# Will this change to a Trainium2 kernel pass its check?

The kernel runs 3 model parts in a row (internvit, dcn, santa) on the 8 cores of one Trainium2 chip. It is written with Tile and Bass and kept as a source tree under src/, which a build step joins into one file. The check builds it, runs it in the instruction-level simulator with the race detector on, and compares the outputs with a reference. The source before the change passes.

## The change

~~~diff
--- a/src/common/consts.py
+++ b/src/common/consts.py
@@ -2,16 +2,19 @@
 from src.common.kinds import ALU, BF16, F32, P
 DIMS = (512, 1024)
 def buffers(first, last):
-    out = [Buf("identity", [P, P], BF16, first, last), Buf("eps", [P, 2], F32, first, last), Buf("ones", [1, P], BF16, first, last)]
+    out = [Buf("identity", [P, P], BF16, first, last), Buf("eps", [P, 2], F32, first, last), Buf("ones", [2, P], BF16, first, last)]
+    out += [Buf("minus_second", [P, 1], F32, first, last)]
     return out + [Buf(f"mean{d}", [P, P], BF16, first, last) for d in DIMS]
 class Consts:
     def __init__(self, nc, sb):
         self.identity, self.eps, self.ones = sb["identity"], sb["eps"], sb["ones"]
+        self.minus_second = sb["minus_second"]
         nc.gpsimd.memset(self.ones[:], 1.0)
         nc.gpsimd.memset(self.identity[:], 0.0)
         nc.gpsimd.affine_select(
             out=self.identity[:], in_=self.identity[:], compare_op=ALU.not_equal, fill=1.0, base=0, pattern=[[-1, P]], channel_multiplier=1
         )
+        nc.vector.tensor_scalar(self.minus_second[:], self.identity[:, 1:2], -1.0, None, ALU.mult)
         nc.vector.memset(self.eps[:, 0:1], 1e-6)
         nc.vector.memset(self.eps[:, 1:2], 1e-5)
         self.mean = {d: sb[f"mean{d}"] for d in DIMS}
--- a/src/common/exchange.py
+++ b/src/common/exchange.py
@@ -1,6 +1,8 @@
 from contextlib import contextmanager
 from src.common.rank import CORES, GROUP
 from src.common.routes import Route, arms
+def pieces(chunks):
+    return range(chunks // 2), range(chunks // 2, chunks)
 class Exchange:
     def __init__(self, tc):
         self.tc, self.cc, self.left = tc, None, None
@@ -26,6 +28,10 @@
         self.cc.wait_inc(sem, inc, acquire=[out])
     def gather(self, out, mine, pattern="R p f -> S p R f"):
         self._broadcast(out, mine, repeat=pattern)
+    def gather_piece(self, out, mine, piece):
+        at = pieces(mine.shape[1])[piece]
+        chunks = slice(at.start, at.stop)
+        self.gather(out[:, :, chunks, :], mine[:, chunks, :], "R p c t -> S p R c t")
     def scatter(self, out, mine, pattern="R p S f -> S p R f"):
         self._broadcast(out, mine, rearrange=pattern)
     def swap(self, landing, mine, slots=False):
--- a/src/common/spread.py
+++ b/src/common/spread.py
@@ -1,7 +1,8 @@
-def split(env, parts, rows):
-    env.nc.vector.tensor_copy(parts[:, 0], rows)
-    env.nc.vector.tensor_sub(parts[:, 1], rows, parts[:, 0])
+from src.common.kinds import ALU
+PARTS = 2
+def split(env, parts, rows, scratch):
+    env.nc.vector.tensor_copy(scratch, rows)
+    env.nc.vector.scalar_tensor_tensor(parts, scratch, env.consts.minus_second[:PARTS], rows, ALU.mult, ALU.add)
 def spread(env, out, parts):
-    for i, part in enumerate(parts):
-        env.nc.tensor.matmul(out, env.consts.ones[:], part, start=i == 0, stop=i == 1)
+    env.nc.tensor.matmul(out, env.consts.ones[:], parts, start=True, stop=True)
 
--- a/src/dcn/first.py
+++ b/src/dcn/first.py
@@ -1,6 +1,6 @@
 from src.common import evac
+from src.common.exchange import pieces
 from src.common.kinds import ALU, ds
-from src.common.matmul import accumulate
 def fold(env, name):
     for i in (0, 1):
         top = env.sb[f"{name}_{i}"]
@@ -17,23 +17,19 @@
     return ap.rearrange("p (q h) t -> p q (h t)", h=2)
 def bias_plus_one(env):
     env.nc.vector.tensor_scalar(env.sb["dcn_bc0p1"][:], env.vectors.cols("dcn_b_c0"), 1.0, None, ALU.add)
-def columns(env, weight, m, ring):
-    nc, sb = env.nc, env.sb
-    ps = ring.next([128, 8, 64])
-    first = accumulate(nc, ps[:], [(env.stream.chunk(weight, c)[:, m * 128 : (m + 1) * 128], sb["dcn_xT"][:, :, c, :]) for c in range(8)])
-    if m == 0:
-        env.order.mark(weight, first)
-    return ps
-def deep(env, ring):
-    for m in (0, 1):
-        ps = columns(env, "dcn_wd1", m, ring)
-        for out in for_both(env, "dcn_hid1", m):
-            evac.relu(env.nc, "act", out, by_pairs(ps[:]), env.vectors.col("dcn_b_d1", m))
-def cross(env, ring):
-    nc, sb = env.nc, env.sb
-    for m in (0, 1):
-        ps = columns(env, "dcn_wc0", m, ring)
-        for out in for_both(env, "dcn_x1", m):
-            bias, own = sb["dcn_bc0p1"][:, m : m + 1], by_pairs(sb["dcn_own"][:, m])
-            nc.vector.scalar_tensor_tensor(out, by_pairs(ps[:]), bias, own, ALU.add, ALU.mult)
+class Columns:
+    def __init__(self, env, weight, m, ring):
+        self.env, self.weight, self.m, self.ps = env, weight, m, ring.next([128, 8, 64])
+    def multiply(self, piece):
+        for c in pieces(8)[piece]:
+            lhsT = self.env.stream.chunk(self.weight, c)[:, self.m * 128 : (self.m + 1) * 128]
+            self.env.nc.tensor.matmul(self.ps[:], lhsT, self.env.sb["dcn_xT"][:, :, c, :], start=c == 0, stop=c == 7)
+def deep(env, group):
+    for out in for_both(env, "dcn_hid1", group.m):
+        evac.relu(env.nc, "act", out, by_pairs(group.ps[:]), env.vectors.col("dcn_b_d1", group.m))
+def cross(env, group):
+    sb, m = env.sb, group.m
+    for out in for_both(env, "dcn_x1", m):
+        bias, own = sb["dcn_bc0p1"][:, m : m + 1], by_pairs(sb["dcn_own"][:, m])
+        env.nc.vector.scalar_tensor_tensor(out, by_pairs(group.ps[:]), bias, own, ALU.add, ALU.mult)
 
--- a/src/dcn/flow.py
+++ b/src/dcn/flow.py
@@ -6,11 +6,15 @@
 from src.santa.config import MINE
 def columns(env):
     ring, sb = env.banks.ring("dcn"), env.sb
+    groups = {w: [first.Columns(env, w, m, ring) for m in (0, 1)] for w in ("dcn_wd1", "dcn_wc0")}
+    for group in groups["dcn_wd1"] + groups["dcn_wc0"]:
+        group.multiply(0)
     first.own_columns(env)
-    first.deep(env, ring)
-    env.exchange.scatter(sb["dcn_hid1r"][:], sb["dcn_hid1"][:])
-    first.cross(env, ring)
-    env.exchange.scatter(sb["dcn_x1r"][:], sb["dcn_x1"][:])
+    for w, empty, name in (("dcn_wd1", first.deep, "hid1"), ("dcn_wc0", first.cross, "x1")):
+        for group in groups[w]:
+            group.multiply(1)
+            empty(env, group)
+        env.exchange.scatter(sb[f"dcn_{name}r"][:], sb[f"dcn_{name}"][:])
     back.finish_second(env)
     y0 = results.FirstHalfOfY0(env)
     for q in (0, 1):
--- a/src/internvit/back.py
+++ b/src/internvit/back.py
@@ -6,23 +6,23 @@
 def first_half(env):
     banks = env.banks.ids("iv_mlp")
     second, up = Project(env, 1, env.banks.ring("iv_second")), mlp.Up(env, 0, banks)
-    up.multiply(0)
-    up.multiply(1)
+    for m in range(4):
+        up.multiply(m, 0)
+    up.multiply(0, 1)
     up.spread(banks[4:6])
-    for m in (0, 1):
-        up.norm(m)
-    for m in (2, 3):
-        up.multiply(m)
+    up.norm(0)
+    for m in (1, 2, 3):
+        up.multiply(m, 1)
         up.norm(m)
     second.project(0)
     second.project(1)
-    second.send()
+    second.x1()
     env.stream.enter("iv_down0", depth=8, after=["iv_xgall1"], upto="sa_wup_7")
-    mlp.down(env, 0, banks[5:] + banks[:1], range(0, 2))
+    mlp.down(env, 0, banks[5:] + banks[:3], range(0, 4))
     second.mean()
-    mlp.down(env, 0, banks[1:3], range(2, 4))
+    mlp.down(env, 0, (banks[3], banks[5]), range(4, 6))
     second.variance()
-    mlp.down(env, 0, banks[3:5] + banks[:3], range(4, 8))
+    mlp.down(env, 0, banks[:2], range(6, 8), ("dve", "dve"))
     send_part(env, 0)
     second.keep()
 def second_half(env):
@@ -36,7 +36,8 @@
     for m in range(4):
         up.norm(m)
     finish.scale(env, 0, finish.total(env, 0, env.banks.ring("iv_small")))
-    env.exchange.gather(env.sb["dcn_xT"][:], env.sb["iv_yT0"][:], "R p c t -> S p R c t")
+    for piece in (0, 1):
+        env.exchange.gather_piece(env.sb["dcn_xT"][:], env.sb["iv_yT0"][:], piece)
     mlp.down(env, 1, banks)
     send_part(env, 1)
     warm.keep(env, banks[2], 5, env.sb["iv_hid1_0"][:])
--- a/src/internvit/front.py
+++ b/src/internvit/front.py
@@ -5,12 +5,12 @@
     def __init__(self, env, half, ring):
         self.env, self.half, self.ring, self.ps = env, half, ring, []
     def project(self, part):
+        sb, half = self.env.sb, self.half
         self.ps.append(self.ring.next([128, 4, 64]))
-        proj.project(self.env, self.half, self.ps[part], part)
-    def send(self):
-        sb, half = self.env.sb, self.half
-        self.env.exchange.gather(sb[f"iv_xgall{half}"][:], sb[f"iv_xg{half}"][:], "R p c t -> S p R c t")
-        proj.keep(self.env, half, self.ps, "xb", "x1")
+        proj.project(self.env, half, self.ps[part], part)
+        self.env.exchange.gather_piece(sb[f"iv_xgall{half}"][:], sb[f"iv_xg{half}"][:], part)
+    def x1(self):
+        proj.keep(self.env, self.half, self.ps, "xb", "x1")
     def mean(self):
         self.statistics = proj.Statistics(self.env, self.half, self.ring)
         self.statistics.mean()
@@ -70,8 +70,7 @@
         env.stream.enter("iv_attend0", depth=8, after=["iv_mixr0"], upto="dcn_wd3_2")
     else:
         env.stream.enter("iv_up0", depth=8, after=["iv_mixr1"], upto="sa_wup_4")
-def send_first(env, first):
-    first.send()
+def load_behind_first(env):
     env.stream.enter("iv_attend0", depth=8, after=["iv_xgall0"], upto="dcn_wd3_5")
 def attention(env, units, steps, folds):
     first = Project(env, 0, units)
@@ -81,7 +80,7 @@
         17: [lambda: send_mix(env, 0)],
         20: [lambda: proj.residual(env, 0, units)],
         22: [lambda: first.project(0)],
-        23: [lambda: first.project(1), lambda: send_first(env, first)],
+        23: [lambda: first.project(1), first.x1, lambda: load_behind_first(env)],
         25: [first.mean],
         27: [first.variance],
         28: [first.keep, lambda: proj.residual(env, 1, units)],
--- a/src/internvit/mlp.py
+++ b/src/internvit/mlp.py
@@ -1,6 +1,6 @@
 from src.common import evac
 from src.common.kinds import ALU
-from src.common.matmul import accumulate
+from src.common.exchange import pieces
 from src.common.pipeline import Group
 from src.common.spread import spread
 from src.internvit.config import CHUNKS
@@ -11,28 +11,29 @@
     def __init__(self, env, half, banks):
         self.env, self.half = env, half
         self.ps = [env.banks.take(b, [128, 512]) for b in banks[:4]]
-    def multiply(self, m):
-        xg = self.env.sb[f"iv_xgall{self.half}"]
-        cols = slice(m * 128, (m + 1) * 128)
-        accumulate(self.env.nc, self.ps[m][:], [(self.env.stream.chunk("iv_wup", c)[:, cols], xg[:, :, c, :]) for c in range(CHUNKS)])
+    def multiply(self, m, part=None):
+        xg, cols = self.env.sb[f"iv_xgall{self.half}"], slice(m * 128, (m + 1) * 128)
+        for c in range(CHUNKS) if part is None else pieces(CHUNKS)[part]:
+            lhsT = self.env.stream.chunk("iv_wup", c)[:, cols]
+            self.env.nc.tensor.matmul(self.ps[m][:], lhsT, xg[:, :, c, :], start=c == 0, stop=c == CHUNKS - 1)
     def spread(self, banks):
         env = self.env
         for k, (name, bank) in enumerate(zip(("iv_mean", "iv_inv_m"), banks)):
             ps = env.banks.take(bank, [128, 8, 64])
-            spread(env, ps[:], [env.sb[f"iv_stats{self.half}"][:, :, i, k, :] for i in (0, 1)])
+            spread(env, ps[:], env.sb[f"iv_stats{self.half}"][:, :, k, :])
             env.nc.scalar.copy(env.sb[name][:], ps[:].rearrange("p r t -> p (r t)"))
     def norm(self, m):
         sb, pre = self.env.sb, self.env.sb[f"iv_pre{m % 2}"][:]
         self.env.nc.vector.scalar_tensor_tensor(pre, sb["iv_mean"][:], sb["iv_coef"][:, m, 0:1], self.ps[m][:], ALU.mult, ALU.add)
         self.env.nc.vector.tensor_mul(pre, pre, sb["iv_inv_m"][:])
         evac.gelu(self.env, sb[f"iv_hid{self.half}_{m}"][:], pre, sb["iv_coef"][:, m, 1:2])
-def down(env, half, banks, chunks=range(CHUNKS)):
+def down(env, half, banks, chunks=range(CHUNKS), engines=("dve", "act")):
     nc, sb = env.nc, env.sb
     part, groups = sb[f"iv_part{half}"], []
     hid = [sb[f"iv_hid{half}_{k}"][:] for k in range(4)]
     for n in chunks:
         pairs = [(env.stream.chunk("iv_wdown", k)[:, n * 128 : (n + 1) * 128], hid[k]) for k in range(4)]
-        engine, out = "act" if n % 2 else "dve", part[:, :, n, :]
+        engine, out = engines[n % 2], part[:, :, n, :]
         def empty(ps, engine=engine, out=out):
             return evac.copy(nc, engine, out, ps.rearrange("p (s t) -> p s t", t=64))
         groups.append(Group([128, 512], [(ALL, pairs)], engine, empty, part[:]))
--- a/src/internvit/plan.py
+++ b/src/internvit/plan.py
@@ -61,9 +61,9 @@
     out += halves("iv_x1", [128, 8, 64], BF16, proj, normed)
     out += halves("iv_c", [128, 8, 64], BF16, proj, normed)
     out += halves("iv_sq", [128, 8, 64], BF16, proj, normed)
-    out += halves("iv_row", [1, 3, 64], F32, proj, normed)
-    out += halves("iv_parts", [1, 2, 2, 64], BF16, proj, down)
-    out += halves("iv_stats", [1, 8, 2, 2, 64], BF16, ("iv_values", "iv_proj1"), up)
+    out += halves("iv_row", [2, 3, 64], F32, proj, normed)
+    out += halves("iv_parts", [2, 2, 2, 64], BF16, proj, down)
+    out += halves("iv_stats", [2, 8, 2, 64], BF16, ("iv_values", "iv_proj1"), up)
     out += halves("iv_xg", [128, 8, 64], BF16, proj, down)
     out += halves("iv_xgall", [128, 8, 8, 64], BF16, ("iv_values", "iv_proj1"), up)
     for m in range(4):
--- a/src/internvit/proj.py
+++ b/src/internvit/proj.py
@@ -1,7 +1,7 @@
 from src.common.kinds import ALU, BF16, repeat
 from src.common.matmul import accumulate
 from src.common.norms import rstd
-from src.common.spread import split
+from src.common.spread import PARTS, split
 from src.common.tokens import OWN
 from src.common.transpose import turn
 from src.internvit.config import CHUNKS, EPS
@@ -47,8 +47,8 @@
     def variance(self):
         env, sb, half = self.env, self.env.sb, self.half
         self._mean(1, self.sq)
-        env.nc.scalar.copy(self.row[:, 0], self.ps[0:1, 0, :])
-        rstd(env, self.row[:, 1], self.ps[0:1, 1, :], EPS, self.row[:, 2])
-        split(env, self.parts, self.row[:, 0:2])
-        env.exchange.gather(sb[f"iv_stats{half}"][:], self.parts, "R p i k t -> S p R i k t")
+        env.nc.scalar.copy(self.row[:, 0], self.ps[0:PARTS, 0, :])
+        rstd(env, self.row[:, 1], self.ps[0:PARTS, 1, :], EPS, self.row[:, 2])
+        split(env, self.parts[:, 0], self.row[:, 0:2], self.parts[:, 1])
+        env.exchange.gather(sb[f"iv_stats{half}"][:], self.parts[:, 0], "R p k t -> S p R k t")
 
--- a/src/santa/norm.py
+++ b/src/santa/norm.py
@@ -1,6 +1,6 @@
 from src.common import halves
 from src.common.kinds import repeat
-from src.common.spread import split, spread
+from src.common.spread import PARTS, split, spread
 from src.dcn.norm import sides
 from src.santa.config import EPS, HALF, MINE, OWN, PAIR
 def tokens(env, chunks=slice(None)):
@@ -29,7 +29,7 @@
             out = self.squares[:].rearrange("p s t -> p (s t)")
             self.nc.tensor.matmul(out, self.weights, self.sb["sa_sq"][:, m, :], start=m == 0, stop=m == HALF - 1)
         for i, ps in enumerate((self.means, self.squares)):
-            self.nc.scalar.copy(stats[:, i, :], ps[0:1].rearrange("p s t -> p (s t)"))
+            self.nc.scalar.copy(stats[:, i, :], ps[0:PARTS].rearrange("p s t -> p (s t)"))
     def send(self):
         self.env.exchange.gather(self.sb["sa_statsr"][:], self.sb["sa_stats"][:], "R p k t -> S p R k t")
 class Spread:
@@ -39,10 +39,10 @@
     def combine(self):
         mine, other = (self.sb["sa_statsr"][:, h::2].rearrange("p q k t -> p k q t") for h in (0, 1))
         halves.combine(self.env, self.rows[:, 0], self.rows[:, 1], self.sb["sa_scratch"][:], mine, other, EPS)
-        split(self.env, self.parts[:], self.rows[:])
+        split(self.env, self.parts[:, 0], self.rows[:], self.parts[:, 1])
     def spread(self, ring):
         ps = ring.next([128, 2, 4, PAIR])
-        spread(self.env, ps[:].rearrange("p k q t -> p (k q t)"), [self.parts[:, i].rearrange("p k q t -> p (k q t)") for i in (0, 1)])
+        spread(self.env, ps[:].rearrange("p k q t -> p (k q t)"), self.parts[:, 0].rearrange("p k q t -> p (k q t)"))
         self.nc.vector.tensor_copy(self.sb["sa_inv"][:], ps[:, 0])
         self.nc.vector.tensor_copy(self.sb["sa_total"][:], ps[:, 1])
 
--- a/src/santa/plan.py
+++ b/src/santa/plan.py
@@ -15,11 +15,11 @@
         Buf("sa_hall", [128, 8, 8, 50], BF16, "dcn_deep2", "sa_up"),
         Buf("sa_c", [128, 8, 48], BF16, "sa_norm", "sa_norm"),
         Buf("sa_sq", [128, 8, 48], BF16, "sa_norm", "sa_norm"),
-        Buf("sa_stats", [1, 2, 48], F32, "sa_norm", "sa_finish"),
-        Buf("sa_statsr", [1, 8, 2, 48], F32, "dcn_deep2", "sa_up"),
-        Buf("sa_scratch", [1, 2, 4, 48], F32, "sa_norm", "sa_up"),
-        Buf("sa_rows", [1, 2, 4, 48], F32, "sa_norm", "sa_up"),
-        Buf("sa_rows_parts", [1, 2, 2, 4, 48], BF16, "sa_norm", "sa_up"),
+        Buf("sa_stats", [2, 2, 48], F32, "sa_norm", "sa_finish"),
+        Buf("sa_statsr", [2, 8, 2, 48], F32, "dcn_deep2", "sa_up"),
+        Buf("sa_scratch", [2, 2, 4, 48], F32, "sa_norm", "sa_up"),
+        Buf("sa_rows", [2, 2, 4, 48], F32, "sa_norm", "sa_up"),
+        Buf("sa_rows_parts", [2, 2, 2, 4, 48], BF16, "sa_norm", "sa_up"),
         Buf("sa_total", [128, 4, 48], F32, "sa_up", "sa_up"),
         Buf("sa_inv", [128, 4, 48], F32, "sa_up", "sa_up"),
         Buf("sa_coef", [128, 8, 2], F32, "sa_up", "sa_up"),
--- a/src/schedule.py
+++ b/src/schedule.py
@@ -52,12 +52,12 @@
 def layers(env):
     sb, meet = env.sb, env.exchange.open
     units, steps = front.keys_and_values(env)
-    with meet([sb[n][:] for n in ("iv_mixr0", "iv_xgall0", "iv_stats0", "iv_mixr1")], 4, "first"):
+    with meet([sb[n][:] for n in ("iv_mixr0", "iv_xgall0", "iv_stats0", "iv_mixr1")], 5, "first"):
         folds = [lambda: dcn_first.fold(env, "dcn_wd1"), lambda: dcn_first.fold(env, "dcn_wc0"), lambda: dcn_first.bias_plus_one(env)]
         front.attention(env, units, steps, folds)
-    with meet([sb[n][:] for n in ("iv_xgall1", "iv_stats1", "iv_recv0")], 3, "second"):
+    with meet([sb[n][:] for n in ("iv_xgall1", "iv_stats1", "iv_recv0")], 4, "second"):
         back.first_half(env)
-    with meet([sb[n][:] for n in ("dcn_xT", "iv_recv1", "dcn_hid1r", "dcn_x1r")], 4, "third"):
+    with meet([sb[n][:] for n in ("dcn_xT", "iv_recv1", "dcn_hid1r", "dcn_x1r")], 5, "third"):
         back.second_half(env)
         y0 = dcn_flow.columns(env)
     env.order.mark("third left", env.exchange.left)
~~~

## Review

The change splits gathers into two pieces, replaces the hi/lo row split by a two-partition form, and reorders bank use in the MLP. How does Exchange open a context, count messages and wait on its semaphore?

~~~text
$ cat -n src/common/exchange.py | sed -n '1,70p'
1	from contextlib import contextmanager
2	from src.common.rank import CORES, GROUP
3	from src.common.routes import Route, arms
4	class Exchange:
5	    def __init__(self, tc):
6	        self.tc, self.cc, self.left = tc, None, None
7	    @contextmanager
8	    def open(self, landing, transfers, stream):
9	        with self.tc.collective(replica_groups=GROUP, shared_outs=landing, sems=transfers + 1, stream=stream) as self.cc:
10	            self.used, self.sources, self.counted = 0, [], 0
11	            yield
12	            assert self.used == transfers, (self.used, transfers)
13	            if len(self.sources) > self.counted:
14	                self.leave()
15	    def leave(self):
16	        new, self.counted = self.sources[self.counted :], len(self.sources)
17	        inc = len(new) * self.tc.nc.gpsimd.remote_dma_broadcast_local_sem_inc
18	        self.left = self.cc.wait_inc(self.cc.sems[0], inc, acquire_for_writing=new, block_collective=True)
19	    def next_sem(self):
20	        self.used += 1
21	        return self.cc.sems[self.used]
22	    def _broadcast(self, out, mine, **form):
23	        sem = self.next_sem()
24	        inc = self.cc.remote_dma_broadcast_einops(out, mine, remote_sem=sem, local_sem=self.cc.sems[0], **form)
25	        self.sources.append(mine)
26	        self.cc.wait_inc(sem, inc, acquire=[out])
27	    def gather(self, out, mine, pattern="R p f -> S p R f"):
28	        self._broadcast(out, mine, repeat=pattern)
29	    def scatter(self, out, mine, pattern="R p S f -> S p R f"):
30	        self._broadcast(out, mine, rearrange=pattern)
31	    def swap(self, landing, mine, slots=False):
32	        sem = self.next_sem()
33	        for arm, rank in arms(self.tc):
34	            to, out = Route(arm, rank ^ 1), landing[:, rank % 2, :] if slots else landing
35	            self.cc.remote_dma(out, mine, remote_sem=sem, pid=to.pid, routing_id=to.routing_id, dma_engine_mask=to.engines)
36	            self.cc.wait_inc(sem, Route(arm, rank, rank ^ 1).engines.bit_count(), acquire=[landing])
37	    def send_to_zero(self, pieces, whole):
38	        sem = self.next_sem()
39	        for arm, rank in arms(self.tc):
40	            to = Route(arm, 0)
41	            for out, mine in pieces(rank):
42	                self.cc.remote_dma(out, mine, remote_sem=sem, pid=to.pid, routing_id=to.routing_id, dma_engine_mask=to.engines)
43	            if rank == 0:
44	                arrivals = [Route(arm, 0, sender).engines.bit_count() * len(list(pieces(sender))) for sender in range(CORES)]
45	                self.cc.wait_inc(sem, sum(arrivals), acquire=[whole])
~~~

Exchange takes transfers + 1 semaphores; each gather or scatter takes one remote semaphore and makes one wait on it. The hazards opened are: remote semaphore supply, PSUM bank reuse, partition counts. The changed first half of the MLP is in back.py: what banks, stream entries and order of statements does the whole file hold before the change?

~~~text
$ cat -n src/internvit/back.py | sed -n '1,60p'
1	from src.common import warm
2	from src.internvit import finish, mlp
3	from src.internvit.front import Project
4	def send_part(env, half):
5	    env.exchange.scatter(env.sb[f"iv_recv{half}"][:], env.sb[f"iv_part{half}"][:].rearrange("p s n t -> p s (n t)"))
6	def first_half(env):
7	    banks = env.banks.ids("iv_mlp")
8	    second, up = Project(env, 1, env.banks.ring("iv_second")), mlp.Up(env, 0, banks)
9	    up.multiply(0)
10	    up.multiply(1)
11	    up.spread(banks[4:6])
12	    for m in (0, 1):
13	        up.norm(m)
14	    for m in (2, 3):
15	        up.multiply(m)
16	        up.norm(m)
17	    second.project(0)
18	    second.project(1)
19	    second.send()
20	    env.stream.enter("iv_down0", depth=8, after=["iv_xgall1"], upto="sa_wup_7")
21	    mlp.down(env, 0, banks[5:] + banks[:1], range(0, 2))
22	    second.mean()
23	    mlp.down(env, 0, banks[1:3], range(2, 4))
24	    second.variance()
25	    mlp.down(env, 0, banks[3:5] + banks[:3], range(4, 8))
26	    send_part(env, 0)
27	    second.keep()
28	def second_half(env):
29	    banks = env.banks.ids("iv_mlp")
30	    up = mlp.Up(env, 1, banks[1:])
31	    up.multiply(0)
32	    up.multiply(1)
33	    up.spread((banks[5], banks[0]))
34	    up.multiply(2)
35	    up.multiply(3)
36	    for m in range(4):
37	        up.norm(m)
38	    finish.scale(env, 0, finish.total(env, 0, env.banks.ring("iv_small")))
39	    env.exchange.gather(env.sb["dcn_xT"][:], env.sb["iv_yT0"][:], "R p c t -> S p R c t")
40	    mlp.down(env, 1, banks)
41	    send_part(env, 1)
42	    warm.keep(env, banks[2], 5, env.sb["iv_hid1_0"][:])
43	def finish_second(env):
44	    finish.scale(env, 1, finish.total(env, 1, env.banks.ring("y0_1")))
~~~

The rotating banks of iv_mlp and dcn matter, since four column groups are now held open at once: where does src/ define the banks, their rings, take and next?

~~~text
$ grep -rnE 'iv_mlp|iv_second|iv_small|ring\(|\.ids\(|class Banks|class Ring|def (take|next|ring|ids)|"dcn"' src
src/internvit/front.py:25:    turns, mms = env.banks.ring("iv_turned"), env.banks.ring("iv_qkv")
src/internvit/front.py:26:    warm.keep(env, env.banks.ids("iv_warm")[0], 14, env.sb["iv_x1"][:, 0:512])
src/internvit/front.py:28:    units.plain = env.banks.ring("iv_early_scores")
src/internvit/front.py:64:        units.plain = env.banks.ring("iv_scores")
src/internvit/front.py:96:    warm.keep(env, env.banks.ids("iv_warm")[0], 5, env.sb["iv_mixT"][:, 0])
src/internvit/plan.py:11:    "iv_mlp": (0, 1, 2, 3, 4, 5),
src/internvit/plan.py:12:    "iv_small": (6, 7),
src/internvit/plan.py:13:    "iv_second": (6, 7, 4),
src/internvit/scores.py:16:        self.plain, self.shifted, self.mixed = (env.banks.ring(f"iv_{use}") for use in ("scores", "shifted", "mixed"))
src/internvit/scores.py:57:    def next(self, shape, dtype=F32):
src/internvit/back.py:7:    banks = env.banks.ids("iv_mlp")
src/internvit/back.py:8:    second, up = Project(env, 1, env.banks.ring("iv_second")), mlp.Up(env, 0, banks)
src/internvit/back.py:29:    banks = env.banks.ids("iv_mlp")
src/internvit/back.py:38:    finish.scale(env, 0, finish.total(env, 0, env.banks.ring("iv_small")))
src/internvit/back.py:44:    finish.scale(env, 1, finish.total(env, 1, env.banks.ring("y0_1")))
src/schedule.py:46:        (0, "dcn", dcn_config.VECTORS),
src/schedule.py:47:        (1, "dcn", dcn_config.MORE_VECTORS),
src/dcn/flow.py:8:    ring, sb = env.banks.ring("dcn"), env.sb
src/dcn/flow.py:21:    ring, norm = env.banks.ring("dcn"), Norm(env, env.banks.ring("dcn_small"))
src/dcn/plan.py:3:BANKS = {"dcn": (0, 1, 2, 3, 4, 5), "dcn_small": (6, 7), "y1": (3,)}
src/common/banks.py:3:class Banks:
src/common/banks.py:9:    def take(self, bank, shape, dtype=F32):
src/common/banks.py:16:    def ids(self, use):
src/common/banks.py:18:    def ring(self, use):
src/common/banks.py:20:class Ring:
src/common/banks.py:23:    def next(self, shape, dtype=F32):
src/common/exchange.py:19:    def next_sem(self):
src/results.py:15:        self.env, self.ring, self.turned = env, env.banks.ring("y0_0"), []
src/results.py:26:    env.nc.scalar.copy(Y1.mine(env), Y1.turn(env, env.banks.ring("y1"), env.sb["dcn_y1"]))
src/results.py:29:    env.nc.scalar.copy(Y0[1].mine(env), Y0[1].turn(env, env.banks.ring("y0_1"), env.sb["iv_yT1"]))
src/results.py:41:    env.nc.vector.tensor_copy(rows.mine(env), rows.turn(env, env.banks.ring("y2"), env.sb[f"sa_yT{half}"]))
src/santa/flow.py:14:    statistics = norm.Statistics(env, env.banks.ring("sa_small"))
src/santa/flow.py:34:    sb, banks = env.sb, env.banks.ids("sa_up")
src/santa/flow.py:35:    warm.keep(env, env.banks.ids("sa_warm")[0], 16, sb["sa_wup_0"][:, 0, 0:512])
src/santa/flow.py:38:    spread.spread(env.banks.ring("sa_spread"))
src/santa/flow.py:44:        mlp.down(env, half, env.banks.ids("sa_down"))
src/santa/flow.py:46:    warm.keep(env, env.banks.ids("sa_warm")[0], 8, sb["sa_wdown_0"][:, 0, 0:512])
src/santa/flow.py:47:    ring = env.banks.ring("sa_total")
src/santa/flow.py:51:        warm.keep(env, env.banks.ids("sa_warm")[0], 5 * (1 - half), sb["sa_wdown_0"][:, 0, 0:512])
~~~

Banks iv_mlp are 0 to 5 and iv_second are 6, 7, 4, so statistics sits on bank 4. How does banks.py hand out a bank that is taken again?

~~~text
$ cat -n src/common/banks.py | sed -n '1,40p'
1	from src.common.kinds import F32, size_of
2	BANK_BYTES, COUNT = 2048, 8
3	class Banks:
4	    def __init__(self, pool, *plans):
5	        self.pool, self.taken = pool, 0
6	        self.plan = {use: ids for plan in plans for use, ids in plan.items()}
7	        assert len(self.plan) == sum(map(len, plans)), "two uses of one name"
8	        assert all(0 <= i < COUNT for ids in self.plan.values() for i in ids)
9	    def take(self, bank, shape, dtype=F32):
10	        n = size_of(dtype)
11	        for d in shape[1:]:
12	            n *= d
13	        assert n <= BANK_BYTES
14	        self.taken += 1
15	        return self.pool.tile(list(shape), dtype, name=f"bank{bank}_{self.taken}", tag=f"bank{bank}", offset=bank * BANK_BYTES)
16	    def ids(self, use):
17	        return self.plan[use]
18	    def ring(self, use):
19	        return Ring(self, self.plan[use])
20	class Ring:
21	    def __init__(self, banks, ids):
22	        self.banks, self.ids, self.turn = banks, ids, 0
23	    def next(self, shape, dtype=F32):
24	        bank = self.ids[self.turn % len(self.ids)]
25	        self.turn += 1
26	        return self.banks.take(bank, shape, dtype)
~~~

The change drops the mark of dcn_wd1 and dcn_wc0. Where does src/ set and use order marks, stream entries and their after lists?

~~~text
$ grep -rnE 'order\.|\.mark\(|class Order|stream\.enter|after=|class Stream|def chunk|def enter|upto' src
src/internvit/front.py:70:        env.stream.enter("iv_attend0", depth=8, after=["iv_mixr0"], upto="dcn_wd3_2")
src/internvit/front.py:72:        env.stream.enter("iv_up0", depth=8, after=["iv_mixr1"], upto="sa_wup_4")
src/internvit/front.py:75:    env.stream.enter("iv_attend0", depth=8, after=["iv_xgall0"], upto="dcn_wd3_5")
src/internvit/back.py:20:    env.stream.enter("iv_down0", depth=8, after=["iv_xgall1"], upto="sa_wup_7")
src/schedule.py:41:    env.stream.enter("load", depth=8, upto="dcn_wc1_15")
src/schedule.py:63:    env.order.mark("third left", env.exchange.left)
src/dcn/first.py:25:        env.order.mark(weight, first)
src/dcn/flow.py:22:    env.stream.enter("dcn_deep2", depth=8, behind="third left", upto="sa_wdown_3")
src/dcn/rest.py:5:def chunk(env, out, weight, x, biases, m):
src/common/stream.py:18:class Stream:
src/common/stream.py:27:    def chunk(self, name, c):
src/common/stream.py:30:    def enter(self, stage, depth=1, behind=None, after=(), upto=None):
src/common/stream.py:32:        n = next((i for i, name in enumerate(names) if name == upto or plan.at[plan.born[name]] > plan.at[stage]), len(names))
src/common/stream.py:40:                self.env.order.hold(section, behind)
src/common/order.py:3:class Order:
src/results.py:33:def store_far(env, name, out, after=()):
src/santa/flow.py:13:    env.stream.enter("sa_norm", depth=8, after=["sa_hall"])
src/build.py:187:        order.append(name)
~~~

Dcn holds four PSUM groups open across own_columns. In what order does flow.py take banks from the dcn ring, and where does finish_second come?

~~~text
$ cat -n src/dcn/flow.py | sed -n '1,60p'
1	from src import results
2	from src.dcn import first, rest
3	from src.dcn.norm import Norm
4	from src.internvit import back
5	from src.santa import norm as santa
6	from src.santa.config import MINE
7	def columns(env):
8	    ring, sb = env.banks.ring("dcn"), env.sb
9	    first.own_columns(env)
10	    first.deep(env, ring)
11	    env.exchange.scatter(sb["dcn_hid1r"][:], sb["dcn_hid1"][:])
12	    first.cross(env, ring)
13	    env.exchange.scatter(sb["dcn_x1r"][:], sb["dcn_x1"][:])
14	    back.finish_second(env)
15	    y0 = results.FirstHalfOfY0(env)
16	    for q in (0, 1):
17	        y0.turn()
18	        y0.copy(q)
19	    return y0
20	def tokens(env):
21	    ring, norm = env.banks.ring("dcn"), Norm(env, env.banks.ring("dcn_small"))
22	    env.stream.enter("dcn_deep2", depth=8, behind="third left", upto="sa_wdown_3")
23	    rest.deep2(env, ring)
24	    results.send_second_half_of_y0(env)
25	    rest.cross1(env, ring, norm)
26	    deep = rest.deep3(env, ring, {0: [norm.statistics, norm.gain]})
27	    results.store_far(env, "y0_1", env.outs[0], ["dcn_statsr"])
28	    santa.prepare(env)
29	    norm.inverse(MINE)
30	    norm.scale(MINE)
31	    return norm, deep
~~~

Each column group takes a full bank of 8 x 64 x 4 = 2048 bytes, so four groups take dcn banks 0 to 3. The projection is split so that each part sends its own chunks. Does proj.project write exactly the chunks of that part into iv_xg before gather_piece reads them?

~~~text
$ cat -n src/internvit/proj.py | sed -n '1,55p'
1	from src.common.kinds import ALU, BF16, repeat
2	from src.common.matmul import accumulate
3	from src.common.norms import rstd
4	from src.common.spread import split
5	from src.common.tokens import OWN
6	from src.common.transpose import turn
7	from src.internvit.config import CHUNKS, EPS
8	def scaled_biases(env):
9	    nc, sb, vec = env.nc, env.sb, env.vectors
10	    nc.vector.tensor_mul(sb["iv_lsb_a"][:], vec.cols("internvit_ls_a"), vec.cols("internvit_b_o"))
11	    nc.vector.tensor_mul(sb["iv_lsb_m"][:], vec.cols("internvit_ls_m"), vec.cols("internvit_b_down"))
12	    nc.vector.tensor_mul(sb["iv_lsg"][:], vec.cols("internvit_ls_a"), vec.cols("internvit_g_m"))
13	def residual(env, half, ring):
14	    nc, sb = env.nc, env.sb
15	    ps = ring.next([128, CHUNKS, OWN], BF16)
16	    for c in range(CHUNKS):
17	        turn(env, ps[:, c, :], sb["iv_own"][:, half, c * 128 : (c + 1) * 128])
18	    xb = sb[f"iv_xb{half}"][:]
19	    nc.vector.tensor_add(xb, ps[:], repeat(sb["iv_lsb_a"][:], 2, OWN))
20	    nc.vector.tensor_mul(sb[f"iv_xbg{half}"][:], xb, env.vectors.spread("internvit_g_m", OWN))
21	    nc.vector.tensor_add(sb[f"iv_xbb{half}"][:], xb, repeat(sb["iv_lsb_m"][:], 2, OWN))
22	def project(env, half, ps, part):
23	    chunks = range(part * CHUNKS // 2, (part + 1) * CHUNKS // 2)
24	    for m in chunks:
25	        pairs = [(env.stream.chunk("iv_wo", r)[:, m * 128 : (m + 1) * 128], env.sb[f"iv_mixr{half}"][:, r, :]) for r in range(8)]
26	        accumulate(env.nc, ps[:, m - chunks.start, :], pairs)
27	    add_scaled(env, env.sb["iv_lsg"][:], ps, env.sb[f"iv_xbg{half}"], env.sb[f"iv_xg{half}"], chunks)
28	def keep(env, half, parts, x, out):
29	    n = CHUNKS // 2
30	    for i, ps in enumerate(parts):
31	        add_scaled(env, env.vectors.cols("internvit_ls_a"), ps, env.sb[f"iv_{x}{half}"], env.sb[f"iv_{out}{half}"], range(i * n, (i + 1) * n))
32	def add_scaled(env, gain, ps, x, out, chunks):
33	    for i, m in enumerate(chunks):
34	        env.nc.vector.scalar_tensor_tensor(out[:, m, :], ps[:, i, :], gain[:, m : m + 1], x[:, m, :], ALU.mult, ALU.add)
35	class Statistics:
36	    def __init__(self, env, half, ring):
37	        self.env, self.half, self.ps = env, half, ring.next([128, 2, OWN])
38	        self.x1, self.c, self.sq, self.row, self.parts = (env.sb[f"iv_{n}{half}"][:] for n in ("x1", "c", "sq", "row", "parts"))
39	        self.weights = env.consts.mean[CHUNKS * 128][:]
40	    def _mean(self, i, x):
41	        for c in range(CHUNKS):
42	            self.env.nc.tensor.matmul(self.ps[:, i, :], self.weights, x[:, c, :], start=c == 0, stop=c == CHUNKS - 1)
43	    def mean(self):
44	        self._mean(0, self.x1)
45	        self.env.nc.vector.tensor_sub(self.c, self.x1, repeat(self.ps[:, 0, :], 1, CHUNKS))
46	        self.env.nc.vector.tensor_mul(self.sq, self.c, self.c)
47	    def variance(self):
48	        env, sb, half = self.env, self.env.sb, self.half
49	        self._mean(1, self.sq)
50	        env.nc.scalar.copy(self.row[:, 0], self.ps[0:1, 0, :])
51	        rstd(env, self.row[:, 1], self.ps[0:1, 1, :], EPS, self.row[:, 2])
52	        split(env, self.parts, self.row[:, 0:2])
53	        env.exchange.gather(sb[f"iv_stats{half}"][:], self.parts, "R p i k t -> S p R i k t")
~~~

Order marks were set for dcn_wd1 and dcn_wc0 in columns. How does order.py consume a mark, and does a name without a mark fail?

~~~text
$ cat -n src/common/order.py | sed -n '1,50p'
1	from concourse import mybir
2	SYNC = mybir.DependencyInfo(mybir.DependencyClass.Sync, mybir.DependencyReason.DATA)
3	class Order:
4	    def __init__(self, tc):
5	        self.tc, self.marks = tc, {}
6	    def mark(self, name, inst):
7	        self.marks[name] = inst.ins
8	    def hold(self, inst, name):
9	        self.tc.add_manual_dep(inst, self.marks[name].name, SYNC, reason=f"held behind {name}")
~~~

Only the name third left is used for a hold and it is still marked in schedule.py line 63, so the dropped marks are closed. The ones constant and the row buffers of internvit and santa grew from one partition to two. Do any lines of src/ that use consts, eps, rstd or combine fix one partition, and which files define these helpers?

~~~text
$ grep -rnE 'consts\.(ones|eps|mean|identity)|def (rstd|combine|split|spread|one|send_part)|rstd\(|halves\.combine|sa_stats\b|sa_rows|sa_scratch|\[0:1\]|\[:1\]|\[0:1,' src
src/internvit/proj.py:39:        self.weights = env.consts.mean[CHUNKS * 128][:]
src/internvit/proj.py:50:        env.nc.scalar.copy(self.row[:, 0], self.ps[0:1, 0, :])
src/internvit/proj.py:51:        rstd(env, self.row[:, 1], self.ps[0:1, 1, :], EPS, self.row[:, 2])
src/internvit/norm_in.py:15:    rstd(env, inv[:, 0:1], mv[:, 1:2], EPS, inv[:, 1:2])
src/internvit/norm_in.py:48:    def spread(self):
src/internvit/mlp.py:18:    def spread(self, banks):
src/internvit/finish.py:7:    pairs = [(env.consts.identity[:], env.sb[f"iv_recv{half}"][:, r, :]) for r in range(8)]
src/internvit/scores.py:29:            self.nc.tensor.matmul(ps[:, i, :], self.sb[f"iv_max{UNITS[u][1]}"][:, i, :], self.env.consts.identity[:], start=True, stop=True)
src/internvit/back.py:4:def send_part(env, half):
src/internvit/back.py:21:    mlp.down(env, 0, banks[5:] + banks[:1], range(0, 2))
src/internvit/qkv.py:12:def one(env, name, width):
src/internvit/qkv.py:14:    return env.consts.identity[:, i : i + 1].broadcast_to([128, width])
src/dcn/norm.py:25:            nc.tensor.matmul(out, self.env.consts.mean[FIRST * 128][:], sb["dcn_x2"][:, m, :], start=m == 0, stop=m == FIRST - 1)
src/dcn/norm.py:38:        nc, sb, weights = self.nc, self.sb, self.env.consts.mean[MINE * 128][:]
src/dcn/norm.py:59:        halves.combine(self.env, view("dcn_inv")[:, :, tokens], total, scratch, mine, other, EPS)
src/common/transpose.py:3:    return env.nc.tensor.transpose(out, in_, env.consts.identity[:n, :n])
src/common/halves.py:3:def combine(env, inv, total, scratch, mine, other, eps):
src/common/halves.py:9:    rstd(env, inv, b, eps, a)
src/common/warm.py:6:        env.nc.tensor.matmul(ps[:], env.consts.identity[:], moving, start=True, stop=True)
src/common/spread.py:1:def split(env, parts, rows):
src/common/spread.py:4:def spread(env, out, parts):
src/common/spread.py:6:        env.nc.tensor.matmul(out, env.consts.ones[:], part, start=i == 0, stop=i == 1)
src/common/vectors.py:24:        env.nc.tensor.transpose(ps[:], env.sb[f"vec_rows{page}"][:], env.consts.identity[:])
src/common/vectors.py:33:    def spread(self, name, width):
src/common/vectors.py:37:        one = self.env.consts.identity[:, start + c : start + c + 1]
src/common/norms.py:8:def rstd(env, out, var, eps, scratch):
src/common/norms.py:11:    nc.scalar.activation(scratch, var, ACT.Ln, bias=env.consts.eps_for(eps)[: var.shape[0]])
src/santa/norm.py:19:        self.weights = env.consts.mean[HALF * 128][:]
src/santa/norm.py:27:        stats = self.sb["sa_stats"]
src/santa/norm.py:32:            self.nc.scalar.copy(stats[:, i, :], ps[0:1].rearrange("p s t -> p (s t)"))
src/santa/norm.py:34:        self.env.exchange.gather(self.sb["sa_statsr"][:], self.sb["sa_stats"][:], "R p k t -> S p R k t")
src/santa/norm.py:38:        self.rows, self.parts = self.sb["sa_rows"], self.sb["sa_rows_parts"]
src/santa/norm.py:39:    def combine(self):
src/santa/norm.py:41:        halves.combine(self.env, self.rows[:, 0], self.rows[:, 1], self.sb["sa_scratch"][:], mine, other, EPS)
src/santa/norm.py:43:    def spread(self, ring):
src/santa/plan.py:18:        Buf("sa_stats", [1, 2, 48], F32, "sa_norm", "sa_finish"),
src/santa/plan.py:20:        Buf("sa_scratch", [1, 2, 4, 48], F32, "sa_norm", "sa_up"),
src/santa/plan.py:21:        Buf("sa_rows", [1, 2, 4, 48], F32, "sa_norm", "sa_up"),
src/santa/plan.py:22:        Buf("sa_rows_parts", [1, 2, 2, 4, 48], BF16, "sa_norm", "sa_up"),
src/santa/finish.py:11:        nc.tensor.matmul(flat, env.consts.identity[:], sb[f"sa_recv{half}"][:, r, :], start=False, stop=r == 7)
~~~

The eps bias is cut by var.shape[0] in norms.py line 11, so two partitions pass. The list shows no ones user besides spread.py line 6. The last down section now gives both of its groups to dve: do the counts of pipeline.py survive two dve groups in a row?

~~~text
$ cat -n src/common/pipeline.py | sed -n '1,80p'
1	class Group:
2	    def __init__(self, shape, parts, engine, evacuate, out, cook=None, cooked=()):
3	        self.shape, self.parts, self.engine, self.evacuate, self.out = shape, parts, engine, evacuate, out
4	        self.cook, self.cooked = cook, cooked
5	class Pipeline:
6	    def __init__(self, env):
7	        self.env = env
8	        self.made = env.tc.alloc_semaphore("groups_made")
9	        self.cooked = env.tc.alloc_semaphore("groups_cooked")
10	        self.empty = {e: env.tc.alloc_semaphore(f"groups_emptied_{e}") for e in ("act", "dve")}
11	    def run(self, name, groups, banks, reads, act_reads=(), dve_reads=()):
12	        nc, made, empty, done = self.env.nc, self.made, self.empty, {}
13	        engines = {"act": nc.scalar, "dve": nc.vector}
14	        counts, last, cooked = {"act": 0, "dve": 0}, [], 0
15	        tiles = [self.env.banks.take(b, groups[0].shape) for b in banks[: len(groups)]]
16	        with self.env.tc.tile_critical(name=name, done=done):
17	            for i, g in enumerate(groups):
18	                ps = tiles[i % len(tiles)]
19	                if i >= len(tiles):
20	                    nc.tensor.wait_ge(*last[i - len(tiles)])
21	                mixed = len({str(view) for view, _ in g.parts}) < len(g.parts)
22	                for n, (view, pairs) in enumerate(g.parts):
23	                    for j, (lhsT, rhs) in enumerate(pairs):
24	                        start = j == 0 and not (mixed and n)
25	                        mm = nc.tensor.matmul(ps[view], lhsT, rhs, start=start, stop=j == len(pairs) - 1, skip_group_check=mixed)
26	                mm.then_inc(made, 1)
27	                engines["dve" if g.cook else g.engine].wait_ge(made, i + 1)
28	                counts[g.engine] += 1
29	                if g.cook:
30	                    counts["dve"] += 1
31	                    cooked += 2
32	                    start, off, end = g.cook
33	                    start(ps[:]).then_inc(self.cooked, 1)
34	                    nc.vector.wait_ge(self.cooked, cooked - 1)
35	                    off(ps[:]).then_inc(empty["dve"], 1)
36	                    nc.vector.wait_ge(empty["dve"], counts["dve"])
37	                    end(ps[:]).then_inc(self.cooked, 1)
38	                    nc.scalar.wait_ge(self.cooked, cooked)
39	                    last.append((empty["dve"], counts["dve"]))
40	                else:
41	                    last.append((empty[g.engine], counts[g.engine]))
42	                g.evacuate(ps[:]).then_inc(empty[g.engine], 1)
43	                done.setdefault((empty[g.engine], counts[g.engine]), []).extend([g.out, *g.cooked])
44	            done.setdefault((made, len(groups)), []).extend(reads)
45	            if cooked:
46	                done.setdefault((self.cooked, cooked), []).extend(dve_reads)
47	            for i, t in enumerate(tiles):
48	                done.setdefault(last[range(i, len(groups), len(tiles))[-1]], []).append(t[:])
49	            done.get((empty["act"], counts["act"]), []).extend(act_reads)
~~~

The pipeline restarts its counts at 0 in each section and maps each count to finished tiles; two dve groups leave the act count at 0. The three down sections of the changed first_half hand banks and engines to the pipeline. How does mlp.py pass the banks into the pipeline, and which tiles does it name as read or written?

~~~text
$ cat -n src/internvit/mlp.py | sed -n '1,50p'
1	from src.common import evac
2	from src.common.kinds import ALU
3	from src.common.matmul import accumulate
4	from src.common.pipeline import Group
5	from src.common.spread import spread
6	from src.internvit.config import CHUNKS
7	ALL = slice(None)
8	def weights(env, name):
9	    return [env.sb[f"{name}_{i}"][:] for i in range(4)]
10	class Up:
11	    def __init__(self, env, half, banks):
12	        self.env, self.half = env, half
13	        self.ps = [env.banks.take(b, [128, 512]) for b in banks[:4]]
14	    def multiply(self, m):
15	        xg = self.env.sb[f"iv_xgall{self.half}"]
16	        cols = slice(m * 128, (m + 1) * 128)
17	        accumulate(self.env.nc, self.ps[m][:], [(self.env.stream.chunk("iv_wup", c)[:, cols], xg[:, :, c, :]) for c in range(CHUNKS)])
18	    def spread(self, banks):
19	        env = self.env
20	        for k, (name, bank) in enumerate(zip(("iv_mean", "iv_inv_m"), banks)):
21	            ps = env.banks.take(bank, [128, 8, 64])
22	            spread(env, ps[:], [env.sb[f"iv_stats{self.half}"][:, :, i, k, :] for i in (0, 1)])
23	            env.nc.scalar.copy(env.sb[name][:], ps[:].rearrange("p r t -> p (r t)"))
24	    def norm(self, m):
25	        sb, pre = self.env.sb, self.env.sb[f"iv_pre{m % 2}"][:]
26	        self.env.nc.vector.scalar_tensor_tensor(pre, sb["iv_mean"][:], sb["iv_coef"][:, m, 0:1], self.ps[m][:], ALU.mult, ALU.add)
27	        self.env.nc.vector.tensor_mul(pre, pre, sb["iv_inv_m"][:])
28	        evac.gelu(self.env, sb[f"iv_hid{self.half}_{m}"][:], pre, sb["iv_coef"][:, m, 1:2])
29	def down(env, half, banks, chunks=range(CHUNKS)):
30	    nc, sb = env.nc, env.sb
31	    part, groups = sb[f"iv_part{half}"], []
32	    hid = [sb[f"iv_hid{half}_{k}"][:] for k in range(4)]
33	    for n in chunks:
34	        pairs = [(env.stream.chunk("iv_wdown", k)[:, n * 128 : (n + 1) * 128], hid[k]) for k in range(4)]
35	        engine, out = "act" if n % 2 else "dve", part[:, :, n, :]
36	        def empty(ps, engine=engine, out=out):
37	            return evac.copy(nc, engine, out, ps.rearrange("p (s t) -> p s t", t=64))
38	        groups.append(Group([128, 512], [(ALL, pairs)], engine, empty, part[:]))
39	    env.pipeline.run(f"iv_down{half}_{chunks.start}", groups, banks, weights(env, "iv_wdown") + hid)
~~~

Those lines do not show how tile_critical settles done or how section semaphores are cleared, so that stays open. Does the changed kernel pass the check?

## Verdict

1. The change halves the xg and dcn_xT gathers, moves the row split to two partitions, and reorders PSUM groups.
2. Exchange gave one slot per send. Now project, lines 22 to 27 of proj.py, writes just its four chunks before gather_piece sends them; each piece has its own slot and acquire. The totals rise by one in three collectives, as declared.
3. PSUM: Up holds banks 0 to 3, spread 4 and 5, projections 6 and 7, statistics 4; down now uses 5, 0, 1, 2, then 3, 5, then 0, 1. The four dcn groups have full banks 0 to 3, emptied before finish_second.
4. Values: minus_second is 0 and -1, so partition 0 holds the rounded row, partition 1 the remainder; a two-row ones matmul sums them. rstd cuts eps by var.shape[0].
5. The dropped marks have no reader: hold is given just "third left".
6. Open: the allocator's check of the semaphore slots, arena placement changes with buffer sizes, the broadcast's encoding of two partitions, and how tile_critical settles done when the last section has dve alone. The last weighs most; DVE counts still cover both groups, and earlier Act writes likely keep their own waits. It likely passes.

Forecast: passes.

## The check

~~~text
tile_stack_internvit_dcn_santa.py: 52 modules, 1681 lines
Relative error of output 0 in the simulator: 2.886e-03
Relative error of output 1 in the simulator: 4.900e-03
Relative error of output 2 in the simulator: 5.467e-03
1 passed
~~~

## What the pass rests on

The changed kernel passed with relative errors of at most 5.467e-03. The reordered down sections step around bank 4, which the second half's statistics hold from mean to variance. Does the build still order the kernel when the section between these two takes bank 4?

The second down section takes banks[3] and banks[5], skipping bank 4. iv_second is (6, 7, 4), so Statistics takes bank 4 as its third tile in mean and writes and reads it again in variance, after that section. With banks[4] in place of banks[5], the new tile must wait for the statistics tile's release, while variance stands behind the section on PE in the traced order. Each likely waits for the other, so Tile's scheduler should find no order and stop at the build.

~~~diff
--- a/src/internvit/back.py
+++ b/src/internvit/back.py
@@ -20,7 +20,7 @@
     env.stream.enter("iv_down0", depth=8, after=["iv_xgall1"], upto="sa_wup_7")
     mlp.down(env, 0, banks[5:] + banks[:3], range(0, 4))
     second.mean()
-    mlp.down(env, 0, (banks[3], banks[5]), range(4, 6))
+    mlp.down(env, 0, (banks[3], banks[4]), range(4, 6))
     second.variance()
     mlp.down(env, 0, banks[:2], range(6, 8), ("dve", "dve"))
     send_part(env, 0)
~~~

The build should fail before any core runs: Tile's scheduler likely reports a deadlock on a tile slot or release, naming a bank4 tile that waits for the statistics tile.

~~~text
tile_stack_internvit_dcn_santa.py: 52 modules, 1681 lines
E   concourse.bass_interp.DeadlockException: Deadlock detected!
E   Tile sa_wdown_1_1827 (needed by I-9576, InstRemoteWaitInc from src/common/stream.py:38) is waiting for a slot of tag 'sa_wdown_1' (without tag= or offset=, a tile's tag is its name) of pool 'arena' (bufs=1); live tiles on the bytes of that tag's free slots: iv_inv_m_1281, iv_pre0_1283.
E   Tile bank4_111_1466 (needed by I-9509, InstRemoteWaitInc from src/common/pipeline.py:16) is waiting for a slot of tag 'bank4' of pool 'banks' (bufs=1); all of that tag's slots are held by bank4_109_1450.
E   If the tiles on a line above must be live at the same time, raise bufs= for their tag or give some of them another tag.
E   If tiles on the same bytes must be live at the same time, give one of them other bytes, for example with offset= or a larger ring window.
Core 0 deadlocked waiting for tile slot sa_wdown_1_1827 (space=SB, bytes=524288, tag=Some("sa_wdown_1_arena_95")) in I-9576
Core 0 deadlocked waiting for tile slot bank4_111_1466 (space=PSUM, bytes=262144, tag=Some("bank4_banks_98")) in I-9509
(cores stuck: [0]; every core's waits and its program are in check.log)
1 failed
~~~

## Why

In `back.py`, `second.mean()` takes bank 4, the third of `iv_second` (6, 7, 4), for the statistics tile, and `second.variance()`, written after the next down section, uses that tile again. The changed section takes banks 3 and 5, and the kernel passed. With only bank 5 replaced by bank 4, Tile's scheduler stopped at the build: `bank4_111_1466`, needed at `pipeline.py` line 16, waited for a slot held by `bank4_109_1450`, by the take count in its name the statistics tile. That run bears out the bank choice alone; no run isolates the gathered pieces, the two-partition split or the arena placement. In these runs, the changed kernel, like the source before it, kept bank 4 out of the down section between `mean` and `variance` and passed; the version that put it there failed.

Read before the verdict: src/common/exchange.py:1-70, src/internvit/back.py:1-60, src/common/banks.py:1-40, src/dcn/flow.py:1-60, src/internvit/proj.py:1-55, src/common/order.py:1-50, src/common/pipeline.py:1-80, src/internvit/mlp.py:1-50.
